# Will this change to a Trainium2 kernel pass its check?

The kernel runs 3 model parts in a row (ditl, santa, persimmon) on the 8 cores of one Trainium2 chip. It is written with Tile and Bass and kept as a source tree under src/, which a build step joins into one file. The check builds it, runs it in the instruction-level simulator with the race detector on, and compares the outputs with a reference. The source before the change passes.

## The change

~~~diff
--- a/src/persimmon/keys.py
+++ b/src/persimmon/keys.py
@@ -1,23 +1,17 @@
-from src.common.groups import Groups
-from src.common.section import section
 from src.common.types import BF16
-def turn(env, m, ns, which, banks):
-    nc, a, c = env.nc, env.arena, env.consts
-    with section(env, "c_keys", which) as s:
-        groups = Groups(env, s, banks)
-        for n in ns:
-            kr = env.stream.get(f"c_k{n // 4}")
-            pair = kr[:, 2 * (n % 4) : 2 * (n % 4) + 2, :]
-            def matmuls(bank):
-                for i in range(8):
-                    last = nc.tensor.transpose(bank.bitcast(BF16)[:, i * 128 : (i + 1) * 128], pair[:, i // 4, (i % 4) * 128 : (i % 4 + 1) * 128], c.ident[:])
-                return last
-            eng, up, copy = ((nc.vector, s.dve, nc.vector.tensor_copy), (nc.scalar, s.act, nc.scalar.copy))[n % 2 and n < 11]
-            groups.run(matmuls, (eng, up, lambda bank: [copy(pair.rearrange("p g f -> p (g f)"), bank.bitcast(BF16))]))
-            if n % 4 == 3 or n == ns[-1]:
-                for up in (s.pe, s.dve, s.act):
-                    s.free(up, kr)
-        s.free(s.pe, c.ident)
-        s.free(s.dve, *a.banks(*banks))
-        s.free(s.act, *a.banks(*banks))
+def units(env, s, groups, ns):
+    nc, c = env.nc, env.consts
+    for n in ns:
+        kr = env.stream.get(f"c_k{n // 4}")
+        pair = kr[:, 2 * (n % 4) : 2 * (n % 4) + 2, :]
+        def matmuls(bank):
+            for i in range(8):
+                last = nc.tensor.transpose(bank.bitcast(BF16)[:, i * 128 : (i + 1) * 128], pair[:, i // 4, (i % 4) * 128 : (i % 4 + 1) * 128], c.ident[:])
+            return last
+        eng, up, copy = ((nc.vector, s.dve, nc.vector.tensor_copy), (nc.scalar, s.act, nc.scalar.copy))[n % 2 and n < 11]
+        bank = env.arena.psum[groups.banks[groups.at % len(groups.banks)]]
+        groups.run(matmuls, (eng, up, lambda bank: [copy(pair.rearrange("p g f -> p (g f)"), bank.bitcast(BF16))]))
+        s.free(up, kr, bank)
+        s.free(s.pe, kr)
+    s.free(s.pe, c.ident)
 
--- a/src/persimmon/layer.py
+++ b/src/persimmon/layer.py
@@ -1,4 +1,6 @@
 from src.common import consts, exchange
+from src.common.groups import Groups
+from src.common.section import section
 from src.persimmon import keys, ln, out, plan, prepare, proj, scores, softmax, values, weights
 from src.persimmon import rotate as turns
 def load(env):
@@ -10,7 +12,14 @@
     prepare.coefficients(env, env.persimmon)
     consts.ready_pool(env)
 def turn_keys(env, ns, which, banks=(6, 7, 4, 5)):
-    keys.turn(env, env.persimmon, ns, which, banks)
+    with section(env, "c_keys", which) as s:
+        keys.units(env, s, Groups(env, s, banks), ns)
+def turn_last_keys(env, ns, banks):
+    units, groups = iter(ns), []
+    def step(s, n):
+        groups or groups.append(Groups(env, s, banks))
+        keys.units(env, s, groups[0], [next(units) for _ in range(n)])
+    return step
 def load_projection(env, i):
     weights.projection(env, i)
 def load_values(env, js):
--- a/src/santa/attention.py
+++ b/src/santa/attention.py
@@ -94,7 +94,7 @@
         env.nc.tensor.wait_ge(a.s.act.sem, a.weighed[N - 1])
         products.run(a.s, 12)
     half(env, m, 1, 0, {1: values, N + 3: project})
-def other(env, m, second):
+def other(env, m, second, keys):
     def queries(a):
         for h in range(2):
             a.queries = qkv.queries(env, m, a.s, 0, h, 4 + h)
@@ -106,9 +106,7 @@
     def turn(a):
         a.nc.tensor.wait_ge(a.s.dve.sem, a.s.dve.n)
         second.turn(a.s, env.gains)
-    def keep_warm(a):
-        for _ in range(2):
-            warm.one(env, 3)
-        a.s.free(a.s.pe, env.consts.ones, env.consts.blocks)
-    half(env, m, 0, 1, {-1: queries, 1: keep_warm, 2: keep_warm, 3: keep_warm, 4: lambda a: out.add(env, m, a.s, 1, 0, env.ditl.y, 1), 5: norm, 7: lambda a: second.level(a.s), N + 3: turn})
+    half(env, m, 0, 1, {
+        -1: queries, 1: lambda a: keys(a.s, 2), 2: lambda a: keys(a.s, 2), 3: lambda a: out.add(env, m, a.s, 1, 0, env.ditl.y, 1),
+        4: norm, 6: lambda a: second.level(a.s), 8: turn})
 
--- a/src/santa/layer.py
+++ b/src/santa/layer.py
@@ -44,10 +44,11 @@
             give(cc, 3, m, 1, i)
         env.stream.behind(*(getattr(m, f"po1{n}") for n in range(4)))
         weights.up(env, range(4))
+        weights.down(env, (0, 1))
     at = {name: env.pack_b.at[name][0] for name in env.pack_b.at}
     env.b_up, env.gains = at["b_up"], (at["g_m"], at["b_m"])
     gains, one, two = env.gains, ln.Second(env, m, 1, c.power3), ln.Second(env, m, 0, c.power4)
-    attention.other(env, m, one)
+    attention.other(env, m, one, persimmon.turn_last_keys(env, range(4), (1, 3)))
     landing = [getattr(m, f"zo0{n}")[:] for n in range(4)] + [m.h2s1a[:], m.h2s1b[:], m.h2s0[:], env.y0_all[:, :, :]]
     with tc.collective(replica_groups=ALL, shared_outs=landing, sems=6) as cc:
         exchange.gather(cc, 2, m.h2s1a[:], m.h21a[:], "R p k i -> S p R k i")
@@ -55,12 +56,11 @@
         exchange.gather(cc, 5, m.h2s1b[:], m.h21b[:], "R p k i -> S p R k i")
         out.products(env, out.Products(env, m, 0, (4, 5, 6, 7)), 12, 0)
         persimmon.coefficients(env)
-        persimmon.turn_keys(env, range(4), 1, (0, 1))
         out.add_bias(env, m, 1, 2, hold_pool=True)
         for i in range(4):
             give(cc, 0, m, 0, i)
         env.stream.behind(*(getattr(m, f"po0{n}") for n in range(4)))
-        weights.down(env, range(4))
+        weights.down(env, (2, 3))
         warm.up(env, 2, 7, 0)
         ffn.up_first(env, m, env.b_up)
         env.stream.pause()
--- a/src/santa/plan.py
+++ b/src/santa/plan.py
@@ -24,10 +24,10 @@
     "v": ([128, 6, 128], BF16, A + 34 * KB),
     "p": ([128, 3, 768], BF16, A + 18 * KB),
     "pt": ([128, 2, 768], BF16, A + 24 * KB),
-    "mixq": ([128, 2, 128], BF16, A + 52 * KB),
-    "nm": ([128, 12], F32, A + 52 * KB + 512),
-    "sums": ([128, 12], F32, A + 52 * KB + 576),
-    "rec": ([128, 12], F32, A + 52 * KB + 640),
+    "mixq": ([128, 2, 128], BF16, A + 67 * KB),
+    "nm": ([128, 12], F32, A + 67 * KB + 512),
+    "sums": ([128, 12], F32, A + 67 * KB + 576),
+    "rec": ([128, 12], F32, A + 67 * KB + 640),
     "mix0": ([128, 2, 384], BF16, A + 3 * KB + 512),
     "mix1": ([128, 2, 384], BF16, A + 2 * KB),
     "pairs32": ([128, 128], F32, A + 27 * KB),
~~~

## Review

Nothing has been printed yet beyond the change itself, which moves key transposes into the attention half, splits weights.down in two, and moves mixq, nm, sums and rec to A + 67 KB. What does the whole of src/santa/plan.py place around A + 52 KB and A + 67 KB?

~~~text
$ cat -n src/santa/plan.py | sed -n '1,80p'
1	from src.common.types import BF16, F32, KB
2	A = 4 * KB
3	T = A + 196 * KB
4	SLOTS = [A + (100 + 8 * i) * KB for i in range(12)]
5	TABLE = {
6	    "wf": ([128, 8, 512], BF16, A + 44 * KB),
7	    "ga": ([128, 2, 2, 8], BF16, A + 58 * KB + 512),
8	    "ga32": ([128, 2, 2, 8], F32, A + 58 * KB + 576),
9	    "fold": ([128, 2, 256], F32, A + 59 * KB),
10	    "rows": ([44, 128], BF16, A + 43 * KB),
11	    "cols": ([128, 44], F32, T + 6688),
12	    "bias": ([128, 4], F32, T + 6880),
13	    "work": ([128, 64], F32, A + 8 * KB),
14	    "brow": ([128, 1024], BF16, A),
15	    "xn": ([128, 1024], BF16, A + 6 * KB),
16	    **{f"xt{g}": ([128, 8, 48], BF16, A + 40 * KB + 768 * g) for g in range(2)},
17	    "xs0": ([128, 8, 8, 48], BF16, A + 12 * KB),
18	    "xs1": ([128, 8, 8, 48], BF16, A + 18 * KB),
19	    "kv": ([128, 2, 96], BF16, A + 42 * KB),
20	    "kvs": ([128, 8, 2, 96], BF16, A + 64 * KB),
21	    "q": ([128, 2, 768], BF16, A + 28 * KB),
22	    "kt": ([128, 768], BF16, A + 31 * KB),
23	    "vt": ([128, 768], BF16, A + 32 * KB + 512),
24	    "v": ([128, 6, 128], BF16, A + 34 * KB),
25	    "p": ([128, 3, 768], BF16, A + 18 * KB),
26	    "pt": ([128, 2, 768], BF16, A + 24 * KB),
27	    "mixq": ([128, 2, 128], BF16, A + 52 * KB),
28	    "nm": ([128, 12], F32, A + 52 * KB + 512),
29	    "sums": ([128, 12], F32, A + 52 * KB + 576),
30	    "rec": ([128, 12], F32, A + 52 * KB + 640),
31	    "mix0": ([128, 2, 384], BF16, A + 3 * KB + 512),
32	    "mix1": ([128, 2, 384], BF16, A + 2 * KB),
33	    "pairs32": ([128, 128], F32, A + 27 * KB),
34	    "pairs16": ([128, 128], BF16, A + 27 * KB + 512),
35	    "zeros": ([1, 128], BF16, A + 27 * KB + 768),
36	    **{f"po1{i}": ([128, 3, 512], BF16, SLOTS[5 + i // 2] + i % 2 * 3 * KB) for i in range(4)},
37	    **{f"po0{i}": ([128, 3, 512], BF16, A + (18, 21, 28, 31)[i] * KB) for i in range(4)},
38	    **{f"zo{g}{i}": ([128, 3, 512], BF16, SLOTS[8 + 2 * g + i // 2] + i % 2 * 3 * KB) for g in range(2) for i in range(4)},
39	    "x11": ([128, 1024], F32, A + 12 * KB),
40	    "x10": ([128, 1024], F32, A + 16 * KB),
41	    "xn21": ([128, 1024], BF16, A + 36 * KB),
42	    "xn20": ([128, 1024], BF16, A + 2 * KB),
43	    "h21a": ([128, 10, 48], BF16, A + 24 * KB),
44	    "h21b": ([128, 6, 48], BF16, A + 24 * KB + 960),
45	    "h20": ([128, 16, 48], BF16, A + 25 * KB + 512),
46	    "h2s1a": ([128, 8, 10, 48], BF16, A + 40 * KB),
47	    "h2s1b": ([128, 8, 6, 48], BF16, A + 47 * KB + 512),
48	    "h2s0": ([128, 8, 16, 48], BF16, A + 52 * KB),
49	    **{f"hid{g}{i}": ([128, 2, 384], BF16, A + (28 + 6 * g) * KB + 1536 * i) for g in range(2) for i in range(4)},
50	    **{f"part1{i}": ([128, 3, 512], BF16, (A + 20 * KB, SLOTS[11], SLOTS[11] + 3 * KB)[i]) for i in range(3)},
51	    **{f"part0{i}": ([128, 3, 512], BF16, A + (52 + 3 * i) * KB) for i in range(4)},
52	    **{f"z{i}": ([128, 3, 512], BF16, A + (64 + 3 * i) * KB) for i in range(4)},
53	    "ya": ([128, 512], BF16, A + 5 * KB),
54	    "yb": ([128, 512], BF16, A + 6 * KB),
55	    **{f"yo{i}": ([128, 512], BF16, SLOTS[3] + i * KB) for i in range(4)},
56	}
~~~

The plan puts kvs at A + 64 KB, 3072 bytes long, so it ends where mixq would begin at A + 67 KB; z1 also begins there, and h2s0 begins at A + 52 KB. In what order does src/santa/layer.py issue the attention, gathers, weight loads and key transposes?

~~~text
$ cat -n src/santa/layer.py | sed -n '1,80p'
1	from src.common import exchange, warm
2	from src.common.section import section
3	from src.common.types import ALL
4	from src.ditl import layer as ditl
5	from src.persimmon import layer as persimmon
6	from src.persimmon import weights as persimmon_weights
7	from src.santa import attention, ffn, fold, ln, out, plan, qkv, weights
8	def load(env):
9	    env.santa = env.arena.table("b", plan.TABLE)
10	    env.pack_b = fold.load(env, env.santa)
11	    out.build(env, env.santa)
12	def early(env):
13	    nc, m = env.nc, env.santa
14	    env.pack_b.turn(nc, env.arena.bank(3), env.consts.ident)
15	    fold.bias(env, m)
16	    weights.out(env)
17	    persimmon_weights.keys(env, (1, 2))
18	def give(cc, slot, m, g, i):
19	    nb = out.ORDER[i]
20	    zs = [getattr(m, f"zo{g}{n}")[:] for n in out.ORDER[i - 1 : i + 1]] if i % 2 else None
21	    exchange.scatter(cc, slot + i // 2, getattr(m, f"zo{g}{nb}")[:], getattr(m, f"po{g}{nb}")[:], "R (S i) t f -> S (R i) t f", i=16, wait=i % 2 == 1, acquire=zs)
22	def attention_half(env):
23	    tc, m, x, c = env.tc, env.santa, env.ditl.y, env.consts
24	    landing = [m.xs0[:], m.xs1[:], m.kvs[:]] + [getattr(m, f"zo1{n}")[:] for n in range(4)]
25	    with tc.collective(replica_groups=ALL, shared_outs=landing, sems=5) as cc:
26	        warm.up(env, 2, 7)
27	        ln.first(env, m, x)
28	        exchange.gather(cc, 0, m.xs1[:], m.xt1[:], "R p k i -> S p R k i")
29	        env.pack_b.out(env.nc, m.cols[:], "b_q", "b_m")
30	        fold.bias_out(env, m)
31	        qkv.keys_values(env, m)
32	        exchange.settle(env, m.xt1)
33	        exchange.gather(cc, 1, m.kvs[:], m.kv[:], "R p k t -> S p R k t")
34	        exchange.gather(cc, 2, m.xs0[:], m.xt0[:], "R p k i -> S p R k i")
35	        out.load(env, m)
36	        persimmon.load(env)
37	        env.stream.behind(m.xt0, m.kv)
38	        persimmon_weights.keys(env, (0,))
39	        persimmon.turn_keys(env, range(4, 12), 0)
40	        warm.up(env, 2, 3, 1)
41	        qkv.later(env, m)
42	        attention.later(env, m, out.Products(env, m, 1, (0, 1, 2, 3)))
43	        for i in range(4):
44	            give(cc, 3, m, 1, i)
45	        env.stream.behind(*(getattr(m, f"po1{n}") for n in range(4)))
46	        weights.up(env, range(4))
47	    at = {name: env.pack_b.at[name][0] for name in env.pack_b.at}
48	    env.b_up, env.gains = at["b_up"], (at["g_m"], at["b_m"])
49	    gains, one, two = env.gains, ln.Second(env, m, 1, c.power3), ln.Second(env, m, 0, c.power4)
50	    attention.other(env, m, one)
51	    landing = [getattr(m, f"zo0{n}")[:] for n in range(4)] + [m.h2s1a[:], m.h2s1b[:], m.h2s0[:], env.y0_all[:, :, :]]
52	    with tc.collective(replica_groups=ALL, shared_outs=landing, sems=6) as cc:
53	        exchange.gather(cc, 2, m.h2s1a[:], m.h21a[:], "R p k i -> S p R k i")
54	        exchange.settle(env, m.h21a)
55	        exchange.gather(cc, 5, m.h2s1b[:], m.h21b[:], "R p k i -> S p R k i")
56	        out.products(env, out.Products(env, m, 0, (4, 5, 6, 7)), 12, 0)
57	        persimmon.coefficients(env)
58	        persimmon.turn_keys(env, range(4), 1, (0, 1))
59	        out.add_bias(env, m, 1, 2, hold_pool=True)
60	        for i in range(4):
61	            give(cc, 0, m, 0, i)
62	        env.stream.behind(*(getattr(m, f"po0{n}") for n in range(4)))
63	        weights.down(env, range(4))
64	        warm.up(env, 2, 7, 0)
65	        ffn.up_first(env, m, env.b_up)
66	        env.stream.pause()
67	        out.sums(env, m, 0, 0, x, 0, 6)
68	        ditl.finish(env, cc, 4)
69	        with section(env, "b_ln2b", 1) as s:
70	            out.add(env, m, s, 0, 1, x, 7)
71	            two.spread(s)
72	        ffn.up(env, m, 1, 2, env.b_up, two.level)
73	        env.stream.pause()
74	        with section(env, "b_ln2c", 1) as s:
75	            two.turn(s, gains)
76	        exchange.gather(cc, 3, m.h2s0[:], m.h20[:], "R p k i -> S p R k i")
77	        ffn.up(env, m, 1, 3, env.b_up)
78	        env.stream.pause()
79	        out.add_bias(env, m, 0, 4)
80	def down(env, cc, slot, g, nb, i, between=None, then=None):
~~~

How does src/santa/attention.py schedule its hooks, engines and PSUM banks in half?

~~~text
$ cat -n src/santa/attention.py | sed -n '1,80p'
1	from src.common import warm
2	from src.common.section import section
3	from src.common.types import ACT, AX, BF16, MAX
4	from src.santa import out, qkv
5	ITEMS = [(t, h) for t in (5, 4, 3, 2, 1, 0) for h in (0, 1)]
6	N = 6
7	class Attention:
8	    def __init__(self, env, m, s, g):
9	        self.env, self.m, self.s, self.nc, self.c, self.first = env, m, s, env.nc, env.consts, N * (1 - g)
10	        zero = [0] * (N + 5)
11	        self.maxed, self.weighed, self.turned, self.out, self.mixed, self.normed, self.back, self.last = (list(zero) for _ in range(8))
12	        self.values = self.queries = 0
13	    def item(self, i):
14	        return ITEMS[self.first + i]
15	    def column(self, t, i):
16	        return t[:, self.first + i : self.first + i + 1]
17	    def scores(self, i):
18	        nc, m, s, c, (t, h) = self.nc, self.m, self.s, self.c, self.item(i)
19	        pair, n = self.env.arena.bank(2 * (i % 2), 2), (t + 1) * 128
20	        q = m.q[:, h, t * 128 : (t + 1) * 128]
21	        nc.tensor.wait_ge(s.act.sem, max(self.weighed[i - 2], self.queries))
22	        for lo in range(0, n, 512):
23	            hi, bank = min(lo + 512, n), pair[:, lo // 512, :]
24	            last = nc.tensor.matmul(bank[:, : hi - lo], q, m.kt[:, lo:hi], start=True, stop=hi < n)
25	        last = nc.tensor.matmul(bank[:, n - 128 - lo : n - lo], c.ident[:], c.causal_t[:], start=False, stop=True)
26	        nc.vector.wait_ge(s.pe.sem, s.pe.up(last))
27	        flat = pair.rearrange("p b f -> p (b f)")[:, :n]
28	        self.maxed[i] = s.dve.up(nc.vector.tensor_reduce(out=self.column(m.nm, i), in_=flat, axis=AX, op=MAX, negate=True))
29	        nc.scalar.wait_ge(s.dve.sem, self.maxed[i])
30	        nc.scalar.wait_ge(s.pe.sem, self.turned[i - 3])
31	        self.weighed[i] = s.act.up(nc.scalar.activation(m.p[:, i % 3, :n], flat, ACT.Exp, bias=self.column(m.nm, i), accum_out=self.column(m.sums, i)))
32	    def turn(self, i):
33	        nc, m, s, c, n = self.nc, self.m, self.s, self.c, (self.item(i)[0] + 1) * 128
34	        bank = self.env.arena.bank(4 + i % 2).bitcast(BF16)
35	        nc.tensor.wait_ge(s.act.sem, self.weighed[i])
36	        nc.tensor.wait_ge(s.dve.sem, self.out[i - 2])
37	        for j in range(0, n, 128):
38	            last = nc.tensor.transpose(bank[:, j : j + 128], m.p[:, i % 3, j : j + 128], c.ident[:])
39	        self.turned[i] = s.pe.up(last)
40	        nc.vector.wait_ge(s.act.sem, self.weighed[i])
41	        s.dve.up(nc.vector.reciprocal(self.column(m.rec, i), self.column(m.sums, i)))
42	        nc.vector.wait_ge(s.pe.sem, self.turned[i])
43	        self.out[i] = s.dve.up(nc.vector.tensor_copy(m.pt[:, i % 2, :n], bank[:, :n]))
44	    def mix(self, i):
45	        nc, m, s, t = self.nc, self.m, self.s, self.item(i)[0]
46	        bank = self.env.arena.bank(6 + i % 2)[:, 0:128]
47	        nc.tensor.wait_ge(s.dve.sem, max(self.out[i], self.last[i - 2], self.values))
48	        for j in range(t + 1):
49	            last = nc.tensor.matmul(bank, m.pt[:, i % 2, j * 128 : (j + 1) * 128], m.v[:, j, :], start=j == 0, stop=j == t)
50	        self.mixed[i] = s.pe.up(last)
51	        nc.scalar.wait_ge(s.pe.sem, self.mixed[i])
52	        nc.scalar.wait_ge(s.dve.sem, self.out[i])
53	        self.normed[i] = s.act.up(nc.scalar.activation(m.mixq[:, i % 2, :], bank, ACT.Copy, scale=self.column(m.rec, i)))
54	    def finish(self, i):
55	        nc, m, s, c, (t, h) = self.nc, self.m, self.s, self.c, self.item(i)
56	        bank = self.env.arena.bank(6 + i % 2).bitcast(BF16)[:, 512:640]
57	        nc.tensor.wait_ge(s.act.sem, self.normed[i])
58	        self.back[i] = s.pe.up(nc.tensor.transpose(bank, m.mixq[:, i % 2, :], c.ident[:]))
59	        nc.vector.wait_ge(s.pe.sem, self.back[i])
60	        mix, full = (m.mix0, m.mix1)[t // 3], self.env.arena.bank(6 + i % 2).bitcast(BF16)
61	        first = 8 * (t % 3)
62	        for j in range(3):
63	            us = [u for u in range(first, first + 8) if u % 3 == j]
64	            at, n = 512 + 16 * (us[0] - first), len(us)
65	            src = full[:, at : at + 48 * n].rearrange("p (u i) -> p u i", i=48)[:, :, 0:16]
66	            dst = mix[:, h, 128 * j + 16 * (us[0] // 3) :][:, 0 : 16 * n].rearrange("p (u i) -> p u i", i=16)
67	            self.last[i] = s.dve.up(nc.vector.tensor_copy(dst, src))
68	        if i == N - 1:
69	            s.free(s.dve, mix)
70	def half(env, m, g, which, between):
71	    c = env.consts
72	    with section(env, f"b_attention{g}", which) as s:
73	        a = Attention(env, m, s, g)
74	        between.get(-1, lambda a: None)(a)
75	        for i in range(N + 4):
76	            for step, at in ((a.scores, i), (a.turn, i - 2), (a.mix, i - 3), (a.finish, i - 4)):
77	                if 0 <= at < N:
78	                    step(at)
79	            between.get(i, lambda a: None)(a)
80	        banks = env.arena.banks
~~~

The layer's order puts attention.other between the two collective blocks; scores takes banks 0 to 3 in pairs, but with g = 0 the first item is 6, so n is at most 384 and pair index 1 is not written there. What do the remaining hooks of src/santa/attention.py use and free?

~~~text
$ cat -n src/santa/attention.py | sed -n '80,116p'
80	        banks = env.arena.banks
81	        s.free(s.pe, m.q, m.kt, m.v, m.p, m.pt, m.mixq, c.ident, c.causal_t)
82	        s.free(s.dve, *banks(4, 5, 6, 7), at=a.last[N - 1])
83	        s.free(s.act, *banks(6, 7), at=a.normed[N - 1])
84	        s.free(s.dve, m.v, m.sums, m.rec, m.pt, *banks(0, 2))
85	        s.free(s.act, m.q, m.p, m.nm, m.sums, m.rec, m.mixq, *banks(0, 2))
86	def later(env, m, products):
87	    def values(a):
88	        a.values = qkv.values(env, m, a.s, 6)
89	        for _ in range(4):
90	            warm.one(env, 7)
91	        a.s.free(a.s.pe, env.consts.ones, env.consts.blocks)
92	    def project(a):
93	        env.nc.tensor.wait_ge(a.s.dve.sem, a.last[N - 1])
94	        env.nc.tensor.wait_ge(a.s.act.sem, a.weighed[N - 1])
95	        products.run(a.s, 12)
96	    half(env, m, 1, 0, {1: values, N + 3: project})
97	def other(env, m, second):
98	    def queries(a):
99	        for h in range(2):
100	            a.queries = qkv.queries(env, m, a.s, 0, h, 4 + h)
101	        a.s.free(a.s.pe, m.xs0, m.wf)
102	        a.s.free(a.s.act, m.bias)
103	    def norm(a):
104	        out.add(env, m, a.s, 1, 1, env.ditl.y, 3)
105	        second.spread(a.s)
106	    def turn(a):
107	        a.nc.tensor.wait_ge(a.s.dve.sem, a.s.dve.n)
108	        second.turn(a.s, env.gains)
109	    def keep_warm(a):
110	        for _ in range(2):
111	            warm.one(env, 3)
112	        a.s.free(a.s.pe, env.consts.ones, env.consts.blocks)
113	    half(env, m, 0, 1, {-1: queries, 1: keep_warm, 2: keep_warm, 3: keep_warm, 4: lambda a: out.add(env, m, a.s, 1, 0, env.ditl.y, 1), 5: norm, 7: lambda a: second.level(a.s), N + 3: turn})
~~~

How does src/santa/ln.py's Second, named by the layer, use engines, banks and waits in level and turn?

~~~text
$ cat -n src/santa/ln.py | sed -n '1,80p'
1	from src.common import norm, warm
2	from src.common.section import section
3	from src.common.types import ACT, ADD, BF16, MUL
4	from src.santa import config as cfg
5	from src.santa import out
6	def halves(ap):
7	    return ap.rearrange("p k (g i) -> p g k i", g=2)[:, :, :, 0:48]
8	def first(env, m, x):
9	    nc, c, a = env.nc, env.consts, env.arena
10	    with section(env, "b_ln1") as s:
11	        ready = norm.normalise(nc, s, m.xn[:], norm.chunks(x), m.work, 3, cfg.EPS, c.minus_half, c.power2, idle=warm.pace(env, 7))[-1]
12	        banks = norm.places(env, 0, 8)
13	        one, two = norm.turn(nc, s, banks, [m.xn[:, k:1024:8] for k in range(8)], c.ident[:], [ready] * 2)
14	        for i, (eng, up, n, lo, hi, copy) in enumerate(((nc.vector, s.dve, one, 0, 5, nc.vector.tensor_copy), (nc.scalar, s.act, two, 5, 8, nc.scalar.copy))):
15	            eng.wait_ge(s.pe.sem, n)
16	            src = halves(a.bank(i).bitcast(BF16)[:, 0 : (hi - lo) * 128].rearrange("p (k t) -> p k t", k=hi - lo))
17	            for g in (1, 0):
18	                xt = (m.xt0, m.xt1)[g]
19	                up.up(copy(xt[:, lo:hi, :], src[:, g]))
20	                s.free(up, xt)
21	        nc.scalar.preload_act_table(ACT.Exp)
22	        s.free(s.dve, x, m.xn, m.work, c.power2, *a.banks(0))
23	        s.free(s.act, *a.banks(0))
24	        s.free(s.pe, c.ident, m.xn, c.ones, c.blocks, *a.banks(7))
25	        s.free(s.pool, c.power2, c.minus_half)
26	class Second:
27	    def __init__(self, env, m, g, power):
28	        self.env, self.m, self.g, self.nc, self.w, self.power = env, m, g, env.nc, out.work(m, g), power
29	    def spread(self, s):
30	        norm.aggregate(self.nc, s, self.w, 2)
31	        s.free(s.dve, self.m.work)
32	    def level(self, s, idle=lambda: None):
33	        m, c, g = self.m, self.env.consts, self.g
34	        x1, xn = ((m.x10, m.xn20), (m.x11, m.xn21))[g]
35	        norm.level(self.nc, s, xn[:], norm.chunks(x1), self.w, 2, cfg.EPS, c.minus_half, self.power, m.pairs32, self.env.arena.bank(0), idle)
36	        s.free(s.pe, m.pairs32)
37	        s.free(s.dve, x1, xn, m.work, self.power, *self.env.arena.banks(0))
38	        s.free(s.pool, self.power, c.minus_half)
39	    def turn(self, s, cols):
40	        nc, m, c, a, g = self.nc, self.m, self.env.consts, self.env.arena, self.g
41	        xn, (first, second) = (m.xn21, (m.h21a, m.h21b)) if g else (m.xn20, (m.h20, m.h20))
42	        for b, ks in ((0, range(0, 5)), (2, range(5, 8))):
43	            tiles = [a.bank(b).bitcast(BF16)[:, 128 * i : 128 * i + 128] for i in range(len(ks))]
44	            for dst, k in zip(tiles, ks):
45	                last = nc.tensor.transpose(dst, xn[:, 128 * k : 128 * k + 128], c.ident[:])
46	            n = s.pe.up(last)
47	            (nc.vector, nc.scalar)[b // 2].wait_ge(s.pe.sem, n)
48	            for src, k in zip(tiles, ks):
49	                for h in range(2):
50	                    tile = k + 8 * h
51	                    out = (m.h21b[:, k - 5 + 3 * h, :] if b else m.h21a[:, k + 5 * h, :]) if g else m.h20[:, tile, :]
52	                    gain, shift = (m.cols[:, i + tile : i + tile + 1] for i in cols)
53	                    if b == 0:
54	                        s.dve.up(nc.vector.tensor_scalar(out=out, in0=src[:, 64 * h : 64 * h + 48], scalar1=gain, scalar2=shift, op0=MUL, op1=ADD))
55	                    else:
56	                        s.act.up(nc.scalar.activation(out, src[:, 64 * h : 64 * h + 48], ACT.Identity, bias=shift, scale=gain))
57	        s.free(s.pe, xn, c.ident)
58	        s.free(s.dve, first, m.cols, *a.banks(0))
59	        s.free(s.act, second, m.cols, *a.banks(2))
~~~

The printed lines free banks and hold PE's waits, but not the code of free; the attention code imports section from src/common/section.py. When does a tile's release count in Section, and does free take the count at the call or at the section's end?

~~~text
$ cat -n src/common/section.py | sed -n '1,40p'
1	from contextlib import contextmanager
2	ENGINES = ("pe", "act", "dve", "pool", "sp")
3	class Count:
4	    def __init__(self, sem):
5	        self.sem, self.n = sem, 0
6	    def up(self, inst, by=1):
7	        inst.then_inc(self.sem, by)
8	        self.n += by
9	        return self.n
10	class Section:
11	    def __init__(self, sems, done):
12	        self.done = done
13	        for name, sem in zip(ENGINES, sems):
14	            setattr(self, name, Count(sem))
15	    def free(self, count, *tensors, at=None):
16	        self.done.setdefault((count.sem, count.n if at is None else at), []).extend(t[:] for t in tensors)
17	@contextmanager
18	def section(env, name, which=0):
19	    done = {}
20	    s = Section(env.sems[which], done)
21	    with env.tc.tile_critical(name=name, done=done):
22	        yield s
23	        for e in ENGINES:
24	            c = getattr(s, e)
25	            if c.n:
26	                done.setdefault((c.sem, c.n), [])
~~~

The change reads groups.banks and groups.at and runs one Groups object across two hooks. How does Groups.run pick banks and which counts does its PE wait on before reusing a bank?

~~~text
$ cat -n src/common/groups.py | sed -n '1,30p'
1	class Groups:
2	    def __init__(self, env, s, banks):
3	        self.env, self.s, self.banks, self.at = env, s, banks, 0
4	        self.freed = {b: None for b in banks}
5	    def run(self, matmuls, *outs):
6	        b = self.banks[self.at % len(self.banks)]
7	        self.at += 1
8	        for count, n in self.freed[b] or ():
9	            self.env.nc.tensor.wait_ge(count.sem, n)
10	        bank = self.env.arena.bank(b)
11	        n = self.s.pe.up(matmuls(bank))
12	        self.freed[b] = []
13	        for engine, count, f in outs:
14	            engine.wait_ge(self.s.pe.sem, n)
15	            for inst in f(bank):
16	                count.up(inst)
17	            self.freed[b].append((count, count.n))
18	        return bank
~~~

Second.level hands bank 0 and pairs32 to norm.level, whose lines are not printed. Which engine in src/common/norm.py writes bank 0, and after which wait?

~~~text
$ cat -n src/common/norm.py | sed -n '1,60p'
1	from src.common.types import ADD, BF16, MUL, POW, SUB
2	def stats(nc, s, x, work, i):
3	    return s.dve.up(nc.vector.bn_stats(out=work[:, 6 * i : 6 * i + 6], in_=x))
4	def normalise(nc, s, out, x, work, groups, eps, minus_half, power, rows=slice(0, 128), idle=lambda count, n: None):
5	    w, at, v, r = work[rows], 6 * groups, power[rows, 0:1], power[rows, 1:2]
6	    nc.vector.wait_ge(s.dve.sem, s.dve.n)
7	    idle(s.dve, 2)
8	    n = s.dve.up(nc.vector.bn_aggr(out=w[:, at : at + 2], in_=w[:, :at]))
9	    nc.vector.wait_ge(s.dve.sem, n)
10	    n = s.dve.up(nc.vector.tensor_scalar(out=v, in0=w[:, at + 1 : at + 2], scalar1=eps, scalar2=None, op0=ADD))
11	    idle(s.dve, 4)
12	    nc.gpsimd.wait_ge(s.dve.sem, n)
13	    n = s.pool.up(nc.gpsimd.tensor_tensor(out=r, in0=v, in1=minus_half[rows], op=POW))
14	    idle(s.pool, 2)
15	    nc.vector.wait_ge(s.pool.sem, n)
16	    return [s.dve.up(nc.vector.tensor_scalar(out=out[:, i * 512 : (i + 1) * 512], in0=part, scalar1=w[:, at : at + 1], scalar2=r, op0=SUB, op1=MUL))
17	            for i, part in enumerate(x)]
18	def aggregate(nc, s, w, groups):
19	    at = 6 * groups
20	    nc.vector.wait_ge(s.dve.sem, s.dve.n)
21	    s.dve.up(nc.vector.bn_aggr(out=w[:, at : at + 2], in_=w[:, :at]))
22	def level(nc, s, out, x, w, groups, eps, minus_half, power, pairs, bank, idle=lambda: None):
23	    at, v, r, acts = 6 * groups, power[:, 0:1], power[:, 1:2], s.act.n
24	    own, mean, between, apart, whole = (w[:, at + i : at + i + 1] for i in (0, 2, 3, 4, 5))
25	    idle()
26	    nc.tensor.wait_ge(s.dve.sem, s.dve.n)
27	    n = s.pe.up(nc.tensor.matmul(bank[:, 0:2], pairs[:], w[:, at : at + 2], start=True, stop=True))
28	    nc.vector.wait_ge(s.pe.sem, n)
29	    step = lambda inst: nc.vector.wait_ge(s.dve.sem, s.dve.up(inst))
30	    step(nc.vector.tensor_copy(w[:, at + 2 : at + 4], bank[:, 0:2]))
31	    idle()
32	    step(nc.vector.tensor_scalar(out=apart, in0=own, scalar1=mean, scalar2=None, op0=SUB))
33	    step(nc.vector.scalar_tensor_tensor(out=whole, in0=apart, scalar=apart, in1=between, op0=MUL, op1=ADD))
34	    n = s.dve.up(nc.vector.tensor_scalar(out=v, in0=whole, scalar1=eps, scalar2=None, op0=ADD))
35	    nc.gpsimd.wait_ge(s.dve.sem, n)
36	    n = s.pool.up(nc.gpsimd.tensor_tensor(out=r, in0=v, in1=minus_half[:], op=POW))
37	    idle()
38	    nc.vector.wait_ge(s.pool.sem, n)
39	    nc.vector.wait_ge(s.act.sem, acts)
40	    for i, part in enumerate(x):
41	        s.dve.up(nc.vector.tensor_scalar(out=out[:, i * 512 : (i + 1) * 512], in0=part, scalar1=mean, scalar2=r, op0=SUB, op1=MUL))
42	    idle()
43	def chunks(x):
44	    return [x[:, i : i + 512] for i in range(0, x.shape[1], 512)]
45	def places(env, first, n):
46	    return [(env.arena.bank(first + 2 * (k // 8) + (k % 8 > 4)).bitcast(BF16)[:, at * 128 : (at + 1) * 128]) for k in range(n) for at in ((k % 8) % 5,)]
47	def turn(nc, s, banks, cols, ident, ready):
48	    for k, (dst, src) in enumerate(zip(banks, cols)):
49	        if k % 4 == 0:
50	            nc.tensor.wait_ge(s.dve.sem, ready[k // 4])
51	        last = nc.tensor.transpose(dst, src, ident)
52	        if k % 8 in (4, 7):
53	            yield s.pe.up(last)
~~~

The hooks call out.add, and the layer calls out.products and out.add_bias, none of which is printed. Which banks and engines do they take in src/santa/out.py, and what do they wait on?

~~~text
$ cat -n src/santa/out.py | sed -n '1,80p'
1	from src.common import bias
2	from src.common.section import section
3	from src.common.types import ADD
4	ORDER = (0, 2, 1, 3)
5	def load(env, m):
6	    halves = [env.ins[name][h : h + 1024] for name in ("santa_b_o", "santa_b_down") for h in (0, 1024)]
7	    bias.load(env.nc.sync, m.brow, halves)
8	def build(env, m):
9	    nc, c = env.nc, env.consts
10	    nc.vector.memset(m.zeros[:], 0.0)
11	    for lo in (0, 64):
12	        rows = slice(lo, lo + 64)
13	        wide = lambda t: t[rows, rows].unsqueeze(1).broadcast_to([64, 2, 64])
14	        nc.vector.tensor_scalar_mul(m.pairs32[rows].rearrange("p (b f) -> p b f", b=2), wide(c.ident32), 0.5)
15	        nc.vector.tensor_copy(m.pairs16[rows].rearrange("p (b f) -> p b f", b=2), wide(c.ident))
16	class Products:
17	    def __init__(self, env, m, g, banks):
18	        self.env, self.m, self.g, self.banks, self.at, self.busy = env, m, g, banks, 0, {}
19	    def run(self, s, n, dve=True):
20	        nc, m, g, w, mix = self.env.nc, self.m, self.g, self.env.stream.get("b_o"), (self.m.mix0, self.m.mix1)[self.g]
21	        for _ in range(n):
22	            nb, j, b = ORDER[self.at // 3], self.at % 3, self.banks[self.at % len(self.banks)]
23	            count, value, before = self.busy.get(b, (None, 0, None))
24	            if before is s:
25	                nc.tensor.wait_ge(count.sem, value)
26	            bank, part = self.env.arena.bank(b), getattr(m, f"po{g}{nb}")
27	            for h in range(2):
28	                last = nc.tensor.matmul(bank, mix[:, h, 128 * j : 128 * j + 128], w[:, h, 512 * nb : 512 * nb + 512], start=h == 0, stop=h == 1)
29	            eng, count, copy = ((nc.scalar, s.act, nc.scalar.copy), (nc.vector, s.dve, nc.vector.tensor_copy))[self.at % 2 and dve]
30	            eng.wait_ge(s.pe.sem, s.pe.up(last))
31	            self.busy[b] = (count, count.up(copy(part[:, j, :], bank)), s)
32	            s.free(count, part)
33	            self.at += 1
34	        s.free(s.pe, mix, w)
35	    def free_own(self, s):
36	        for b in self.banks:
37	            count, value, section = self.busy.get(b, (None, 0, None))
38	            if section is s:
39	                s.free(count, self.env.arena.psum[b], at=value)
40	def products(env, p, n, which):
41	    with section(env, "b_out", which) as s:
42	        p.run(s, n)
43	        p.free_own(s)
44	def add(env, m, s, g, pair, x, b):
45	    nc, c = env.nc, env.consts
46	    ps, own, cols = env.arena.bank(b), slice(64 * g, 64 * g + 64), slice(512 * pair, 512 * pair + 512)
47	    nc.tensor.matmul(ps, m.pairs16[own], x[own, cols], start=True, stop=False, skip_group_check=True)
48	    halves = [(h, slice(64 * h, 64 * h + 48)) for h in range(2)]
49	    for h, rows in halves:
50	        nc.tensor.matmul(ps[rows], c.ones[32 * h : 32 * h + 1, 0:48], m.brow[32 * h : 32 * h + 1, cols], start=False, stop=False, skip_group_check=True)
51	    zs = [getattr(m, f"zo{g}{pair + 2 * h}") for h in range(2)]
52	    for t in range(3):
53	        for h, rows in halves:
54	            last = nc.tensor.matmul(ps[rows], c.fold[:, t, :], zs[h][:, t, :], start=False, stop=t == 2, skip_group_check=True)
55	    nc.vector.wait_ge(s.pe.sem, s.pe.up(last))
56	    n = s.dve.up(nc.vector.bn_stats(out=work(m, g)[:, 6 * pair : 6 * pair + 6], in_=ps))
57	    nc.scalar.wait_ge(s.dve.sem, n)
58	    x1 = (m.x10, m.x11)[g]
59	    s.act.up(nc.scalar.copy(x1[:, cols], ps))
60	    s.free(s.pe, m.pairs16, x, m.brow, c.ones, c.fold, *zs)
61	    s.free(s.dve, m.work)
62	    s.free(s.act, x1, *env.arena.banks(b))
63	def work(m, g):
64	    return m.work[:, 32 * g : 32 * g + 32]
65	def sums(env, m, g, pair, x, which, b):
66	    with section(env, "b_x1", which) as s:
67	        add(env, m, s, g, pair, x, b)
68	def add_bias(env, m, g, first, hold_pool=False):
69	    nc, a, c, x1 = env.nc, env.arena, env.consts, (m.x10, m.x11)[g]
70	    with section(env, "b_bd", 0) as s:
71	        for pair in range(2):
72	            b, cols = first + pair, slice(512 * pair, 512 * pair + 512)
73	            for h in range(2):
74	                p = slice(64 + 32 * h, 65 + 32 * h)
75	                last = nc.tensor.matmul(a.bank(b)[64 * h : 64 * h + 64], c.ones[p, 0:64], m.brow[p, cols], start=True, stop=True)
76	            nc.vector.wait_ge(s.pe.sem, s.pe.up(last))
77	            s.dve.up(nc.vector.tensor_tensor(out=x1[:, cols], in0=a.bank(b), in1=x1[:, cols], op=ADD))
78	            s.free(s.dve, *a.banks(b))
79	        if hold_pool:
80	            nc.gpsimd.wait_ge(s.pe.sem, s.pe.n)
~~~

Hazard so far: at hook 3 out.add writes bank 1 with no PE wait of its own while the DVE copy of unit 2 reads it. Section wraps its body in tile_critical and no line printed so far says whether waits are added inside it. Where do the docs describe tile_critical and its done argument?

~~~text
$ grep -rnE 'tile_critical|critical section' docs
(library or docs, not printed)
~~~

The Tile page, lines 118 to 165, covers critical sections. Does that page order accesses inside a section, and handle one tensor freed at several counts?

~~~text
$ cat -n docs/trainium-docs/programming-models/02-tile.md | sed -n '114,175p'
(library or docs, not printed)
~~~

The Tile page says that the instructions of a tile_critical body get no waits among themselves from Tile, and that with done= a tile listed under several keys counts as finished once all of them are reached. The layer's lines after 80 hold the next collective, where z1 at A + 67 KB may land. When are the z tiles opened as landing relative to attention.other?

~~~text
$ cat -n src/santa/layer.py | sed -n '80,140p'
80	def down(env, cc, slot, g, nb, i, between=None, then=None):
81	    m = env.santa
82	    part = ffn.down(env, m, g, nb, i, between)
83	    if then:
84	        then(env)
85	    exchange.scatter(cc, slot, getattr(m, f"z{nb}")[:], part[:], "R (S i) t f -> S (R i) t f", i=16)
86	    env.stream.sent(part)
87	def add_up(env, slots, g, nbs, which, b, go=False):
88	    ys = ffn.add_up(env, env.santa, g, nbs, which, b, env.persimmon.work if g else None, go)
89	    return [(slot, [env.y1[g][nb][r] for r in range(8)], y, env.y1[g][nb]) for slot, nb, y in zip(slots, nbs, ys)]
90	def store(env, g, nb):
91	    cols = slice(nb * 512, (nb + 1) * 512)
92	    with exchange.on_core_0(env):
93	        env.nc.sync.dma_start(out=env.outs[1][384 * g : 384 * g + 384, cols].rearrange("(r i) f -> r i f", i=48), in_=env.y1[g][nb])
94	def block_1(env):
95	    tc, m, stream = env.tc, env.santa, env.stream
96	    with tc.collective(replica_groups=ALL, shared_outs=[m.z0[:], m.z1[:], m.z2[:], m.z3[:]], sems=4) as cc:
97	        for i, nb in enumerate(out.ORDER):
98	            down(env, cc, i, 1, nb, i)
99	            ditl.store(env, i)
100	            if i:
101	                persimmon.load_projection(env, i - 1)
102	        ffn.up(env, m, 0, 0, env.b_up)
103	        stream.pause()
104	        ditl.store(env, 4)
105	        env.later += add_up(env, (1, 5), 1, (0, 2), 1, 6)
106	def block_0(env):
107	    tc, m, c, stream = env.tc, env.santa, env.persimmon, env.stream
108	    with tc.collective(replica_groups=ALL, shared_outs=[c.hp[:], c.hs[:], c.xr[:], env.y1[1][:, :, :, :], m.z0[:]], sems=8) as cc:
109	        ffn.up(env, m, 0, 1, env.b_up)
110	        stream.pause()
111	        ditl.store(env, 5)
112	        persimmon.load_values(env, (0,))
113	        env.later += add_up(env, (2, 6), 1, (1, 3), 0, 7)
114	        ffn.up(env, m, 0, 2, env.b_up, persimmon.level(env))
115	        stream.pause()
116	        persimmon.norm(env)
117	        persimmon.share(env, cc, 0, 7)
118	        exchange.to_core_0(env, cc, *env.later)
119	        ffn.up(env, m, 0, 3, env.b_up)
120	        stream.pause()
121	        stream.behind(c.h, c.hp)
122	        persimmon.load_values(env, (1, 2))
123	        persimmon.load_output(env)
124	        store(env, 1, 0)
125	        store(env, 1, 2)
126	        down(env, cc, 3, 0, 0, 0, persimmon.project(env), persimmon.rotate)
127	        persimmon.share_rows(env, cc, 4)
128	        store(env, 1, 1)
129	        store(env, 1, 3)
130	    landing = [m.z1[:], m.z2[:], m.z3[:], c.mixes[:], c.ys[:], env.y1[0][:, :, :, :]]
131	    with tc.collective(replica_groups=ALL, shared_outs=landing, sems=9) as cc:
132	        down(env, cc, 0, 0, 2, 1, persimmon.score(env))
133	        persimmon.maxima(env)
134	        down(env, cc, 1, 0, 1, 2, persimmon.exponents(env))
135	        down(env, cc, 2, 0, 3, 3, persimmon.weigh(env), lambda env: persimmon.mix(env, cc, 3))
136	        sends = [send for i, nb in enumerate((0, 2, 1)) for send in add_up(env, (4 + i,), 0, (nb,), 2 - 2 * (i % 2), 4 + i % 2)]
137	        warm.up(env, 3, 2, 0)
138	        sends.append(persimmon.output(env, 7))
139	        sends += add_up(env, (8,), 0, (3,), 1, 5, go=True)
140	        exchange.to_core_0(env, cc, *sends)
~~~

The z tiles open as landings in block_1, after attention_half in file order. At hook 3, PE has waited for out[0] and weighed[1], both older than unit 2's DVE copy from bank 1. Does the check report that bank?

## Verdict

1. The change puts key units 0 to 3 into attention half 0, in banks 1 and 3, and moves out.add(bank 1) from hook 4 to 3, norm(bank 3) from 5 to 4, level to 6, turn to 8.
2. Before, keep_warm's PE matmuls and norm's out.add touched bank 3 in this half, and out.add alone took bank 1. Key units 0 to 3 ran in a section of their own, issued after this half.
3. Scores: n is at most 384, so banks 1 and 3 stay free.
4. Bank 3: finish(0) at i=4 waits normed[0], which follows unit 3's ACT copy. Closed.
5. Bank 1: hook 2 issues unit 2's DVE copy after out[0]. Then PE waits weighed[1] in scores(3) and turn(1), out[-1]=0, and out[0] in mix(0). out.add has no PE wait. Nothing orders its start=True matmul after that copy. One hook later, mix(1) would wait out[1], which follows it. Among the instructions of one section's body Tile puts no waits. It likely fires.
6. Level: turn(4) waits weighed[4] for bank 0. Turn: turn(5) waits weighed[5] for bank 2, and mix(5) precedes the h21 writes over pt. Closed.
7. A+67 KB: kvs ends there, and z1 is opened as a landing in block_1. Likely closed.

Forecast: data race.

## The check

~~~text
tile_stack_ditl_santa_persimmon.py: 50 modules, 2068 lines
E   concourse.bass_interp.WorkerRaceCondition: Worker process crashed during simulation: 1 (exit code 1), 3 (exit code 1), 4 (exit code 1), 5 (exit code 1), 7 (exit code 1)
E   Worker 1 raised bass_rust.PsumBankConflict: PSUM bank conflict (core 0): PE WRITE(pair0) and the earlier DVE READ(pair0) both use PSUM bank 1, partitions 0-31, and nothing orders them: the earlier instruction is DVE instruction #208 and engine PE is only synchronized with DVE instructions through #207. Two engines may not access one 2048-byte PSUM bank within the same 32-partition quadrant at the same time, reads included and whether or not their bytes overlap (here partitions 0-127 on DVE and 0-127 on PE): the bank is one single-ported RAM per partition and the hardware does not arbitrate. On trn2 the NEFF runs to completion and NRT reports TRAINIUM_NC_ERROR_TYPE_PSUM_COLLISION (NRT_EXEC_COMPLETED_WITH_ERR, code 1004), a colliding read can return corrupted data and a colliding Activation or DVE write is mostly dropped; measured for every pairing of a PE write, an Activation read or write and a DVE read or write in one block, clean across quadrants and across banks. Order the two with a semaphore wait, or put them on different banks. (neuron-cc's scheduler fences such pairs, in a
E   Prior Instruction I-2770 : DVE TensorCopy wait:S[pe1]>=90 out=[dt.bfloat16@timed_kernel/w_c_k0_2203_set+2048:[[4096, 128], [1, 1024]]] in=[dt.bfloat16@pair0_set+1024:[[2048, 128], [1, 1024]]]  update:S[dve1]++1 layer=timed_kernel
E   Current Instruction I-2806 :  PE Matmult out=[dt.float32@pair0_set+512:[[1024, 128], [1, 512]]] in=[dt.bfloat16@timed_kernel/a_y_114_set+65536:[[1024, 64], [1, 512]], dt.bfloat16@timed_kernel/b_pairs16_1365_set+8192:[[128, 64], [1, 128]]] start_tensor_calc=True stop_tensor_calc=False tile_size=(64, 128) tile_position=(64, 0)  layer=timed_kernel
E   Prior READ AP: PhysicalAccessPattern(ap=[[2048, 128], [1, 1024]], offset=1024, dtype=dt.bfloat16, dynamic_ap_info=None, memref='pair0', memsetref='pair0_set', shape_register=None, bass_ap=None)
E   Current WRITE AP: PhysicalAccessPattern(ap=[[1024, 128], [1, 512]], offset=512, dtype=dt.float32, dynamic_ap_info=None, memref='pair0', memsetref='pair0_set', shape_register=None, bass_ap=None)
E   Prior Instruction Traceback:
E     File "test_sim_stack_ditl_santa_persimmon.py", line 1161, in test_tile_stack_ditl_santa_persimmon
E       _rtest()
E     File "test_sim_stack_ditl_santa_persimmon.py", line 867, in test_tile_stack_ditl_santa_persimmon
E       _ret = tile_stack_ditl_santa_persimmon_kernel(tc, ins, outs)
E     File "src/main.py:24, in tile_stack_ditl_santa_persimmon_kernel
E       schedule__run(env)
E     File "src/schedule.py:8, in schedule__run
E       santa_layer__attention_half(env)
E     File "src/santa/layer.py:51, in santa_layer__attention_half
E       santa_attention__other(env, m, one, persimmon_layer__turn_last_keys(env, range(4), (1, 3)))
E     File "src/santa/attention.py:109, in santa_attention__other
E       santa_attention__half(env, m, 0, 1, {
E     File "src/santa/attention.py:79, in santa_attention__half
E       between.get(i, lambda a: None)(a)
E     File "src/santa/attention.py:110, in <lambda>
E       -1: queries, 1: lambda a: keys(a.s, 2), 2: lambda a: keys(a.s, 2), 3: lambda a: santa_out__add(env, m, a.s, 1, 0, env.ditl.y, 1),
E     File "src/persimmon/layer.py:21, in step
E       persimmon_keys__units(env, s, groups[0], [next(units) for _ in range(n)])
E     File "src/persimmon/keys.py:13, in persimmon_keys__units
E       groups.run(matmuls, (eng, up, lambda bank: [copy(pair.rearrange("p g f -> p (g f)"), bank.bitcast(common_types__BF16))]))
E     File "src/common/groups.py:15, in run
E       for inst in f(bank):
E     File "src/persimmon/keys.py:13, in <lambda>
E       groups.run(matmuls, (eng, up, lambda bank: [copy(pair.rearrange("p g f -> p (g f)"), bank.bitcast(common_types__BF16))]))
E   Current Instruction Traceback:
E     File "test_sim_stack_ditl_santa_persimmon.py", line 1161, in test_tile_stack_ditl_santa_persimmon
E       _rtest()
E     File "test_sim_stack_ditl_santa_persimmon.py", line 867, in test_tile_stack_ditl_santa_persimmon
E       _ret = tile_stack_ditl_santa_persimmon_kernel(tc, ins, outs)
E     File "src/main.py:24, in tile_stack_ditl_santa_persimmon_kernel
E       schedule__run(env)
E     File "src/schedule.py:8, in schedule__run
E       santa_layer__attention_half(env)
...
E       -1: queries, 1: lambda a: keys(a.s, 2), 2: lambda a: keys(a.s, 2), 3: lambda a: santa_out__add(env, m, a.s, 1, 0, env.ditl.y, 1),
E     File "src/santa/out.py:47, in santa_out__add
E       nc.tensor.matmul(ps, m.pairs16[own], x[own, cols], start=True, stop=False, skip_group_check=True)
E   (The other workers' errors are in this exception's `raised`, and on stderr.)
1 failed
~~~

## Finding the cause

The check reports bank 1 of pair0: PE's out.add write at src/santa/out.py:47 against the DVE key copy #208, with PE ordered through #207. Workers 1, 3, 4, 5 and 7 crashed. Do the other workers' messages in check.log name the same pair?

~~~text
$ grep -rnE 'PSUM bank conflict|RaceCondition|Prior Instruction I-|Current Instruction I-' check.log
379:E   concourse.bass_interp.WorkerRaceCondition: Worker process crashed during simulation: 1 (exit code 1), 3 (exit code 1), 4 (exit code 1), 5 (exit code 1), 7 (exit code 1)
380:E   Worker 1 raised bass_rust.PsumBankConflict: PSUM bank conflict (core 0): PE WRITE(pair0) and the earlier DVE READ(pair0) both use PSUM bank 1, partitions 0-31, and nothing orders them: the earlier instruction is DVE instruction #208 and engine PE is only synchronized with DVE instructions through #207. Two engi
382:E   Prior Instruction I-2770 : DVE TensorCopy wait:S[pe1]>=90 out=[dt.bfloat16@timed_kernel/w_c_k0_2203_set+2048:[[4096, 128], [1, 1024]]] in=[dt.bfloat16@pair0_set+1024:[[2048, 128], [1, 1024]]]  update:S[dve1]++1 layer=timed_kernel
383:E   Current Instruction I-2806 :  PE Matmult out=[dt.float32@pair0_set+512:[[1024, 128], [1, 512]]] in=[dt.bfloat16@timed_kernel/a_y_114_set+65536:[[1024, 64], [1, 512]], dt.bfloat16@timed_kernel/b_pairs16_1365_set+8192:[[128, 64], [1, 128]]] start_tensor_calc=True stop_tensor_calc=False tile_size=(64, 128) tile_po
~~~

The bank conflict names hook 3's lambda. What do the last lines of src/santa/attention.py look like now?

~~~text
$ cat -n src/santa/attention.py | sed -n '95,116p'
95	        products.run(a.s, 12)
96	    half(env, m, 1, 0, {1: values, N + 3: project})
97	def other(env, m, second, keys):
98	    def queries(a):
99	        for h in range(2):
100	            a.queries = qkv.queries(env, m, a.s, 0, h, 4 + h)
101	        a.s.free(a.s.pe, m.xs0, m.wf)
102	        a.s.free(a.s.act, m.bias)
103	    def norm(a):
104	        out.add(env, m, a.s, 1, 1, env.ditl.y, 3)
105	        second.spread(a.s)
106	    def turn(a):
107	        a.nc.tensor.wait_ge(a.s.dve.sem, a.s.dve.n)
108	        second.turn(a.s, env.gains)
109	    half(env, m, 0, 1, {
110	        -1: queries, 1: lambda a: keys(a.s, 2), 2: lambda a: keys(a.s, 2), 3: lambda a: out.add(env, m, a.s, 1, 0, env.ditl.y, 1),
111	        4: norm, 6: lambda a: second.level(a.s), 8: turn})
~~~

Unit 2's copy is DVE #208 in the message, and a wait before out.add can take the count that this copy reaches. Which count is the last on DVE when src/persimmon/keys.py ends hook 2?

~~~text
$ cat -n src/persimmon/keys.py | sed -n '1,20p'
1	from src.common.types import BF16
2	def units(env, s, groups, ns):
3	    nc, c = env.nc, env.consts
4	    for n in ns:
5	        kr = env.stream.get(f"c_k{n // 4}")
6	        pair = kr[:, 2 * (n % 4) : 2 * (n % 4) + 2, :]
7	        def matmuls(bank):
8	            for i in range(8):
9	                last = nc.tensor.transpose(bank.bitcast(BF16)[:, i * 128 : (i + 1) * 128], pair[:, i // 4, (i % 4) * 128 : (i % 4 + 1) * 128], c.ident[:])
10	            return last
11	        eng, up, copy = ((nc.vector, s.dve, nc.vector.tensor_copy), (nc.scalar, s.act, nc.scalar.copy))[n % 2 and n < 11]
12	        bank = env.arena.psum[groups.banks[groups.at % len(groups.banks)]]
13	        groups.run(matmuls, (eng, up, lambda bank: [copy(pair.rearrange("p g f -> p (g f)"), bank.bitcast(BF16))]))
14	        s.free(up, kr, bank)
15	        s.free(s.pe, kr)
16	    s.free(s.pe, c.ident)
~~~

The traceback shows schedule.run calling attention_half at src/schedule.py:8, a file whose order was left open in the review. In what order does it call the layers?

~~~text
$ cat -n src/schedule.py | sed -n '1,30p'
1	from src.ditl import layer as ditl
2	from src.persimmon import layer as persimmon
3	from src.santa import layer as santa
4	def run(env):
5	    ditl.attention_half(env)
6	    ditl.feed_forward_half(env, santa.load)
7	    santa.early(env)
8	    santa.attention_half(env)
9	    santa.block_1(env)
10	    santa.block_0(env)
~~~

The listing prints one worker's message only, that of worker 1 (core 0), for bank 1; the DVE count at the end of hook 2 is unit 2's copy, because unit 3 copies on ACT; schedule.run calls attention_half before block_1, so z1 lands later in that order. Does the kernel pass once PE waits for that count before out.add?

The message names the PE matmul at src/santa/out.py:47 writing bank 1 of pair0 while DVE instruction #208, the key copy from src/persimmon/keys.py:13, may still read it; PE is ordered with DVE only through #207. Hook 2 issues unit 2 (bank 1, DVE copy) and unit 3 (bank 3, ACT copy). At i=3 PE waits for weighed[1] and out[0], both issued before that copy, and out.add has no PE wait of its own. Both instructions are in one section's body, where Tile puts no waits among the instructions, so nothing holds the matmul back. The change set this off by putting key units in bank 1 and moving out.add to hook 3 of src/santa/attention.py, before mix(1) waits for out[1].

~~~diff
--- a/src/santa/attention.py
+++ b/src/santa/attention.py
@@ -100,6 +100,12 @@
             a.queries = qkv.queries(env, m, a.s, 0, h, 4 + h)
         a.s.free(a.s.pe, m.xs0, m.wf)
         a.s.free(a.s.act, m.bias)
+    def last_keys(a):
+        keys(a.s, 2)
+        a.copied = a.s.dve.n
+    def add(a):
+        a.nc.tensor.wait_ge(a.s.dve.sem, a.copied)
+        out.add(env, m, a.s, 1, 0, env.ditl.y, 1)
     def norm(a):
         out.add(env, m, a.s, 1, 1, env.ditl.y, 3)
         second.spread(a.s)
@@ -107,6 +113,6 @@
         a.nc.tensor.wait_ge(a.s.dve.sem, a.s.dve.n)
         second.turn(a.s, env.gains)
     half(env, m, 0, 1, {
-        -1: queries, 1: lambda a: keys(a.s, 2), 2: lambda a: keys(a.s, 2), 3: lambda a: out.add(env, m, a.s, 1, 0, env.ditl.y, 1),
+        -1: queries, 1: lambda a: keys(a.s, 2), 2: last_keys, 3: add,
         4: norm, 6: lambda a: second.level(a.s), 8: turn})
 
~~~

The bank 1 conflict should go away, since PE now waits for the DVE count of unit 2's copy before out.add. Bank 3 is held by normed[0], so no second conflict is expected there, and the kernel likely passes with the hooks where the change put them.

~~~text
tile_stack_ditl_santa_persimmon.py: 50 modules, 2074 lines
Relative error of output 0 in the simulator: 2.409e-03
Relative error of output 1 in the simulator: 4.862e-03
Relative error of output 2 in the simulator: 5.117e-03
1 passed
~~~

The fix was run again with one part left out at a time (lines of the changed kernel):
- src/santa/attention.py:103: needed; without it: E   NameError: name 'last_keys' is not defined
- src/santa/attention.py:110: needed; without it: E   concourse.bass_interp.WorkerRaceCondition: Worker process crashed during simulation: 1 (exit code 1), 2 (exit code 1), 3 (exit code 1), 5 (exit code 1), 6 (exit code 1), 7 (exit code 1)

## Why

In src/santa/attention.py the change runs key units 2 and 3 in hook 2 and out.add in hook 3, inside one section. Unit 2's DVE copy reads bank 1 of pair0, and out.add's first matmul (src/santa/out.py:47) writes that bank. Tile adds no waits between the instructions of a tile_critical body (02-tile.md), and PE's latest DVE wait, for out[0], stopped before that copy. The check reported PsumBankConflict: DVE #208, with PE synchronized only through #207. With a PE wait before out.add for the DVE count at the end of hook 2, the kernel passed; with the hook edit left out, WorkerRaceCondition came back.

In attention half 0, out.add's write to bank 1 held where no earlier copy of that half read the bank, or where PE first waited for that copy's count, and failed where PE's waits stopped short of it.

Read before the verdict: src/santa/plan.py:1-80, src/santa/layer.py:1-80, src/santa/attention.py:1-80, src/santa/attention.py:80-116, src/santa/ln.py:1-80, src/common/section.py:1-40, src/common/groups.py:1-30, src/common/norm.py:1-60, src/santa/out.py:1-80, docs/trainium-docs/programming-models/02-tile.md:114-175, src/santa/layer.py:80-140.
